# Will this change to a Trainium2 kernel pass its check?

The kernel runs 3 model parts in a row (unet, mamba780, pythia1b) on the 8 cores of one Trainium2 chip. It is written with Tile and Bass and kept as a source tree under src/, which a build step joins into one file. The check builds it, runs it in the instruction-level simulator with the race detector on, and compares the outputs with a reference. The source before the change passes.

## The change

~~~diff
--- a/src/common/vectors.py
+++ b/src/common/vectors.py
@@ -10,13 +10,13 @@
     ("dtc", "const", 4576, (96, 5), F32),
     ("vm", "const", 4608, (128, 19), F32),
     ("vp", "const", 4704, (128, 80), F32),
-    ("vrow_t", "w_pythia", 36864, (4, 512), BF),
-    ("vrow_p", "w_pythia", 38144, (80, 128), BF),
-    ("vrow_g", "w_pythia", 38400, (3, 128), BF),
-    ("vrow_h", "w_pythia", 38656, (6, 128), BF),
-    ("dtsrc", "w_pythia", 38912, (3, 6), BF),
-    ("dtrow", "w_pythia", 38944, (3, 96), BF),
-    ("headsel", "w_pythia", 39168, (6, 3, 128), F32),
+    ("vrow_t", "w_pythia", 65536, (4, 512), BF),
+    ("vrow_p", "w_pythia", 66560, (80, 128), BF),
+    ("vrow_g", "w_pythia", 66816, (3, 128), BF),
+    ("vrow_h", "w_pythia", 67072, (6, 128), BF),
+    ("dtsrc", "w_pythia", 67328, (3, 6), BF),
+    ("dtrow", "w_pythia", 67360, (3, 96), BF),
+    ("headsel", "w_pythia", 67584, (6, 3, 128), F32),
 ]
 UNET = ("g_r1", "b_r1", "b_c1c", "time", "g_r2", "b_r2", "b_c2c", "g_at", "b_at", "b_o")
 HEAD = dict(bq_own=0, bk_own=1, bv_own=2, bq_sh=3, bk_sh=4, bv_sh=5)
--- a/src/loads.py
+++ b/src/loads.py
@@ -36,15 +36,15 @@
                + [(s.wdb, s.wdb[:, 0:10, 96:128], rows(low[0:1280], 10)), (s.wdb, s.wdb[:, 10:12, 96:128], rows(low[1280:1536], 2))])
 def scores(k):
     s, i = k.s, k.i
-    return 10, repeated(s.wz, i["mamba780_w_z"][:, :], [(0, 5), (5, 10)])
+    return 8, (repeated(s.wz, i["mamba780_w_z"][:, :], [(0, 5), (5, 10)]) + by_chunk(s.pk, i["pythia1b_w_k"][:, :], 2) + by_chunk(s.pv, i["pythia1b_w_v"][:, :], 2))
 def keys(k):
-    return 13, cache(k.s.kn, k.i["pythia1b_k_past"])
+    return 15, cache(k.s.kn, k.i["pythia1b_k_past"])
+def proj(k):
+    return 2, by_chunk(k.s.po, k.i["pythia1b_w_o"][:, :], 2)
 def project(k):
-    return 7, by_chunk(k.s.wmo, k.i["mamba780_w_o"][:, :], 3) + by_chunk(k.s.pup, k.i["pythia1b_w_up"][:, :], 8)
+    return 4, by_chunk(k.s.wmo, k.i["mamba780_w_o"][:, :], 3) + by_chunk(k.s.pup, k.i["pythia1b_w_up"][:, :], 8)
 def tail(k):
-    return 2, by_chunk(k.s.pk, k.i["pythia1b_w_k"][:, :], 2)
-def tail_out(k):
-    return 4, by_chunk(k.s.pv, k.i["pythia1b_w_v"][:, :], 2)
+    return 15, cache(k.s.val, k.i["pythia1b_v_past"])
 def norm(k):
-    return 6, cache(k.s.val, k.i["pythia1b_v_past"]) + by_chunk(k.s.po, k.i["pythia1b_w_o"][:, :], 2) + by_chunk(k.s.pdown, k.i["pythia1b_w_down"][:, :], 8)
+    return 2, by_chunk(k.s.pdown, k.i["pythia1b_w_down"][:, :], 8)
 
--- a/src/mamba/output.py
+++ b/src/mamba/output.py
@@ -1,14 +1,13 @@
-from src.common import exchange, stream
+from src.common import exchange
 from src.common.types import OP, X
 from src.mamba.config import EPS, OUT, TAIL
 INNER = 3072
-def tail(k, loads):
+def tail(k):
     nc, s = k.nc, k.s
     with exchange.opened(k, [s.mg24all[:], s.ss24all[:]], 2) as cc:
         exchange.gather(k, cc, [(s.mg24all[:], s.mg24[:].rearrange("p n t -> p (n t)"), "R p f -> S p R f", None), (s.ss24all[:], s.ss24[:], "R p f -> S (R p) f", None)])
     done = {(k.pe, 2): [s.mg24all[:], s.ss24all[:], s.onesf[:], s.wmo[:]], (k.dve, 2): [s.y1t[:], s.r24[:], s.xres24[:], *k.whole(6, 7)], (k.pool, 1): [s.r24[:], s.mhalf[:]]}
     with k.tc.tile_critical(name="mamba_tail_out", done=done):
-        stream.issue(k, done, loads, [(k.pe, 1)])
         for c in range(24):
             m = nc.tensor.matmul(k.bank(6, TAIL, OUT), lhsT=s.mg24all[:, c // 3, TAIL * (c % 3) : TAIL * (c % 3) + TAIL], rhs=s.wmo[:, c, :], start=c == 0, stop=c == 23)
         m.then_inc(k.pe, 1)
@@ -19,29 +18,27 @@
         nc.gpsimd.tensor_tensor(s.r24[:, 1:2], s.r24[:, 0:1], s.mhalf[0:TAIL], OP.pow).then_inc(k.pool, 1)
         nc.vector.wait_ge(k.pool, 1)
         nc.vector.scalar_tensor_tensor(s.y1t[:], k.bank(6, TAIL, OUT), s.r24[:, 1:2], s.xres24[:], OP.mult, OP.add).then_inc(k.dve, 1)
-def everything(k):
+def scales(k):
     nc, s = k.nc, k.s
-    v = nc.vector
-    rows = [k.y1d[128 * tt : 128 * tt + 128, :] for tt in range(3)]
+    done = {(k.pool, 1): [s.r2[:], s.mhalf[:]], (k.dve, 2): [s.ssall[:], s.r2[:]]}
+    with k.tc.tile_critical(name="mamba_scales", done=done):
+        nc.vector.reduce_sum(s.r2[:, 0:3], s.ssall[:].rearrange("p r f -> p (r f)").rearrange("p (q t) -> p t q", t=3), axis=X).then_inc(k.dve, 1)
+        nc.vector.wait_ge(k.dve, 1)
+        nc.vector.tensor_scalar(s.r2[:, 0:3], s.r2[:, 0:3], 1.0 / INNER, EPS, OP.mult, OP.add).then_inc(k.dve, 1)
+        nc.gpsimd.wait_ge(k.dve, 2)
+        nc.gpsimd.tensor_tensor(s.r2[:, 3:6], s.r2[:, 0:3], s.mhalf[:].broadcast_to([128, 3]), OP.pow).then_inc(k.pool, 1)
+def block(k, tt):
+    nc, s = k.nc, k.s
+    rows, y = k.y1d[128 * tt : 128 * tt + 128, :], getattr(s, f"y1_{tt}")
     x = [s.mgall0, s.mgall1, s.mgall2]
-    with exchange.opened(k, rows, 3) as cc:
-        done = {(k.pe, 3): [*(m[:] for m in x), s.wmo[:]], (k.pool, 1): [s.r2[:], s.mhalf[:]], (k.dve, 5): [s.ssall[:], s.r2[:], s.xres[:], *k.whole(0, 2, 4)]}
-        for tt in range(3):
-            done[(k.dve, 3 + tt)] = done.get((k.dve, 3 + tt), []) + [getattr(s, f"y1_{tt}")[:]]
-        with k.tc.tile_critical(name="mamba_out", done=done):
-            v.reduce_sum(s.r2[:, 0:3], s.ssall[:].rearrange("p r f -> p (r f)").rearrange("p (q t) -> p t q", t=3), axis=X).then_inc(k.dve, 1)
-            v.wait_ge(k.dve, 1)
-            v.tensor_scalar(s.r2[:, 0:3], s.r2[:, 0:3], 1.0 / INNER, EPS, OP.mult, OP.add).then_inc(k.dve, 1)
-            nc.gpsimd.wait_ge(k.dve, 2)
-            nc.gpsimd.tensor_tensor(s.r2[:, 3:6], s.r2[:, 0:3], s.mhalf[:].broadcast_to([128, 3]), OP.pow).then_inc(k.pool, 1)
-            v.wait_ge(k.pool, 1)
-            for tt in range(3):
-                for c in range(24):
-                    m = nc.tensor.matmul(k.bank(2 * tt, 128, OUT), lhsT=x[c % 3][:, c // 3, 128 * tt : 128 * tt + 128], rhs=s.wmo[:, c, :], start=c == 0, stop=c == 23)
-                m.then_inc(k.pe, 1)
-                v.wait_ge(k.pe, tt + 1)
-                v.scalar_tensor_tensor(getattr(s, f"y1_{tt}")[:], k.bank(2 * tt, 128, OUT), s.r2[:, 3 + tt : 4 + tt], s.xres[:, tt, :], OP.mult, OP.add).then_inc(k.dve, 1)
-        exchange.gather(k, cc, [(rows[tt], getattr(s, f"y1_{tt}")[:], "R p c -> S p (R c)", None) for tt in range(3)])
-    for tt in range(3):
-        nc.sync.dma_start(out=k.o[1][128 * tt : 128 * tt + 128, :], in_=rows[tt])
+    with exchange.opened(k, [rows], 1) as cc:
+        done = {(k.pe, 1): [*(m[:] for m in x), s.wmo[:]], (k.dve, 1): [y[:], s.r2[:], s.xres[:], *k.whole(2 * (tt % 2))]}
+        with k.tc.tile_critical(name=f"mamba_out{tt}", done=done):
+            for c in range(24):
+                m = nc.tensor.matmul(k.bank(2 * (tt % 2), 128, OUT), lhsT=x[c % 3][:, c // 3, 128 * tt : 128 * tt + 128], rhs=s.wmo[:, c, :], start=c == 0, stop=c == 23)
+            m.then_inc(k.pe, 1)
+            nc.vector.wait_ge(k.pe, 1)
+            nc.vector.scalar_tensor_tensor(y[:], k.bank(2 * (tt % 2), 128, OUT), s.r2[:, 3 + tt : 4 + tt], s.xres[:, tt, :], OP.mult, OP.add).then_inc(k.dve, 1)
+        exchange.gather(k, cc, [(rows, y[:], "R p c -> S p (R c)", None)])
+    nc.sync.dma_start(out=k.o[1][128 * tt : 128 * tt + 128, :], in_=rows)
 
--- a/src/pythia/intake.py
+++ b/src/pythia/intake.py
@@ -28,7 +28,7 @@
         nc.gpsimd.tensor_tensor(s.lmv[:, 3:4], s.lmv[:, 2:3], s.mhalf[0:B], OP.pow).then_inc(k.pool, 1)
         v.wait_ge(k.pool, 1)
         v.tensor_scalar(s.pn[:], s.yg[:, 0:1536], s.lmv[:, 0:1], s.lmv[:, 3:4], OP.subtract, OP.mult).then_inc(k.dve, 1)
-        busy(k, 16, 6)
+        busy(k, 4, 6)
         nc.tensor.wait_ge(k.dve, 7)
         for c in range(12):
             m = nc.tensor.matmul(k.bank(5, 128, B, B * c), lhsT=s.pn[:, 128 * c : 128 * c + 128], rhs=s.ident[0:B, 0:B], start=True, stop=True)
--- a/src/schedule.py
+++ b/src/schedule.py
@@ -26,7 +26,7 @@
     steps.prepare(k)
     vectors.turn_pythia(k)
     m_in.prepare(k)
-    proj.output(k)
+    proj.output(k, loads.proj(k))
     m_pr.taps(k)
     cache.turn_keys(k, 0, 6, (6, 7))
 def mamba(k):
@@ -35,19 +35,22 @@
     m_in.local_moves(k)
     m_tail.tail(k, loads.tail(k))
     gates.gate(k, 0)
-    m_out.tail(k, loads.tail_out(k))
+    m_out.tail(k)
     p_in.receive(k)
-    cache.turn_keys(k, 6, 12, (6, 7))
     gates.gate(k, 1)
+def pythia(k):
+    p_in.norm(k, loads.norm(k))
     gates.gate(k, 2)
     gates.grams(k)
-def pythia(k):
-    p_in.norm(k, loads.norm(k))
-    k.nc.sync.dma_start(out=k.o[0][:, :], in_=k.y0d[:, 0:1280])
+    cache.turn_keys(k, 6, 12, (6, 7))
     ssd.mix(k)
     heads.heads(k)
     p_in.residual(k)
-    m_out.everything(k)
     p_out.down(k)
+    m_out.scales(k)
+    m_out.block(k, 0)
     p_out.finish(k)
+    m_out.block(k, 1)
+    m_out.block(k, 2)
+    k.nc.sync.dma_start(out=k.o[0][:, :], in_=k.y0d[:, 0:1280])
 
--- a/src/unet/attention.py
+++ b/src/unet/attention.py
@@ -51,9 +51,9 @@
         for tt in range(NT[h]):
             m = t.matmul(k.bank(BANKP[h], 64, 128, 128 * tt), lhsT=hd.tok[h][:, tt, :], rhs=s.ident[:], start=True, stop=True)
         m.then_inc(k.pe, 1)
-    values(0), values(1), first("s", 0, 0), first("s", 1, 0), first(0, 0, 1), turn("s"), first(0, 1, 2)
-    second("s", 0, 2), second("s", 1, 2), second("s", 2, 2), first(0, 2, 3), first(0, 3, 4), second("s", 3, 3), values(2)
-    first(1, 0, 5), first(1, 1, 6), turn(0), values(3)
+    values(0), values(1), busy(k, 8, 5), first("s", 0, 0), first("s", 1, 0), busy(k, 2, 5), first(0, 0, 1), busy(k, 2, 5)
+    turn("s"), first(0, 1, 2), busy(k, 2, 5), second("s", 0, 2), second("s", 1, 2), second("s", 2, 2), first(0, 2, 3), busy(k, 2, 6)
+    first(0, 3, 4), second("s", 3, 3), values(2), first(1, 0, 5), busy(k, 2, 6), first(1, 1, 6), busy(k, 1, 6), turn(0), values(3)
     second(0, 0, 7), second(0, 1, 7), second(0, 2, 7), mix("s"), first(1, 2, 7), second(0, 3, 9), first(1, 3, 8), back("s")
     mix(0), busy(k, 3, 6), turn(1), second(1, 0, 14), second(1, 1, 14), second(1, 2, 14), back(0), second(1, 3, 15), busy(k, 2, 6), mix(1), busy(k, 3, 6), back(1), busy(k, 6, 6)
 def scalar_engine(k, hd):
--- a/src/unet/proj.py
+++ b/src/unet/proj.py
@@ -1,9 +1,9 @@
-from src.common import exchange
+from src.common import exchange, stream
 from src.common.types import OP
 from src.common.vectors import UNET
 from src.common.warm import busy
 from src.unet.config import T
-def output(k):
+def output(k, loads):
     nc, s = k.nc, k.s
     t, v, a = nc.tensor, nc.vector, nc.scalar
     steps = [(s.wos[:, i, :], s.mixs_all[:].rearrange("p r f -> p (r f)")[:, i * T : i * T + T]) for i in range(4)]
@@ -13,6 +13,7 @@
         done = {(k.pe, 2): [s.wos[:], s.wo0[:], s.wo1[:], s.mixs_all[:], s.mix0_all[:], s.mix1_all[:]], (k.pe, 5): [s.qsel[:], s.pb[:], s.ident[:], s.ones[:], *k.whole(6)],
                 (k.dve, 1): [s.y0a[:]], (k.dve, 2): [s.y0b[:], s.x1a[:], s.x1b[:], s.uvec[:], *k.whole(0, 2)], (k.act, 3): [s.y0tok[:], s.pb[:], *k.whole(2, 4, 5)]}
         with k.tc.tile_critical(name="unet_proj", done=done):
+            stream.issue(k, done, loads, [(k.pe, 1)])
             for lo, hi in ((0, 4), (4, 12), (12, 20)):
                 if lo == 12:
                     busy(k, 12, 6)
~~~

## Review

The diff moves seven w_pythia tiles in src/common/vectors.py to offsets from 65536 upward and moves several loads. Which other tiles are placed under the names w_pythia or w_mamba, at which offsets and in which plan files?

~~~text
$ grep -rnE 'w_pythia|\("(wz|pk|pv|po|kn|val|wmo|pup|pdown|r2|y1_|xres|ssall|mgall|mg24all|y1t|wos|wo0|pn|yg)[a-z0-9_]*",' src
src/main.py:26:    k.y1d = nc.dram_tensor("y1_rows", [384, 1536], BF)
src/mamba/plan.py:3:    ("wz", "w_mamba", 0, (128, 12, 384), BF),
src/mamba/plan.py:4:    ("wmo", "w_mamba", 9216, (128, 24, 192), BF),
src/mamba/plan.py:9:    ("mgall0", "late", 0, (128, 8, 384), BF),
src/mamba/plan.py:10:    ("mgall1", "late", 6144, (128, 8, 384), BF),
src/mamba/plan.py:11:    ("mgall2", "w_mamba", 0, (128, 8, 384), BF),
src/mamba/plan.py:22:    ("xres", "act", 25344, (128, 3, 192), BF),
src/mamba/plan.py:36:    ("xres24", "late", 10240, (24, 192), BF),
src/mamba/plan.py:45:    ("mg24all", "act", 30240, (128, 8, 72), BF),
src/mamba/plan.py:47:    ("y1t", "act", 31488, (24, 192), BF),
src/mamba/plan.py:48:    ("r24", "act", 31872, (24, 2), F32),
src/mamba/plan.py:54:    ("ssall", "const", 9504, (128, 8, 9), F32),
src/mamba/plan.py:55:    ("r2", "act", 36160, (128, 6), F32),
src/pythia/plan.py:3:    ("pdown", "w_unet", 0, (128, 8, 2048), BF),
src/pythia/plan.py:4:    ("pq", "w_pythia", 0, (128, 16, 256), BF),
src/pythia/plan.py:5:    ("pk", "w_pythia", 8192, (128, 16, 256), BF),
src/pythia/plan.py:6:    ("pv", "w_pythia", 16384, (128, 16, 256), BF),
src/pythia/plan.py:7:    ("pup", "w_pythia", 24576, (128, 16, 1024), BF),
src/pythia/plan.py:8:    ("kn", "w_unet", 18432, (128, 24, 256), BF),
src/pythia/plan.py:9:    ("po", "w_pythia", 57344, (128, 2, 2048), BF),
src/pythia/plan.py:10:    ("kt", "w_pythia", 65536, (128, 2, 24, 128), BF),
src/pythia/plan.py:11:    ("val", "w_mamba", 18432, (128, 24, 256), BF),
src/pythia/plan.py:12:    ("yg", "const", 5184, (24, 2048), BF),
src/pythia/plan.py:18:    ("pn", "act", 36288, (24, 1536), BF),
src/pythia/plan.py:33:    ("up", "w_pythia", 0, (128, 8, 24), F32),
src/pythia/plan.py:34:    ("part", "w_pythia", 768, (128, 384), F32),
src/pythia/plan.py:35:    ("parts8", "w_pythia", 2304, (128, 8, 48), F32),
src/pythia/plan.py:36:    ("fsum", "w_pythia", 3840, (128, 48), F32),
src/pythia/plan.py:37:    ("xb", "w_pythia", 4064, (24, 256), F32),
src/pythia/plan.py:38:    ("bsl", "w_pythia", 5088, (24, 2, 256), BF),
src/pythia/plan.py:39:    ("xsl", "w_pythia", 6112, (24, 256), BF),
src/pythia/plan.py:40:    ("res", "w_pythia", 6624, (24, 256), BF),
src/pythia/plan.py:41:    ("out2", "w_pythia", 8192, (24, 2048), BF),
src/common/arena.py:7:    "w_pythia": (70816, 77824),
src/common/vectors.py:13:    ("vrow_t", "w_pythia", 36864, (4, 512), BF),
src/common/vectors.py:14:    ("vrow_p", "w_pythia", 38144, (80, 128), BF),
src/common/vectors.py:15:    ("vrow_g", "w_pythia", 38400, (3, 128), BF),
src/common/vectors.py:16:    ("vrow_h", "w_pythia", 38656, (6, 128), BF),
src/common/vectors.py:17:    ("dtsrc", "w_pythia", 38912, (3, 6), BF),
src/common/vectors.py:18:    ("dtrow", "w_pythia", 38944, (3, 96), BF),
(43 lines in all)
~~~

The result placed kt at w_pythia 65536, the new vrow_t offset, and placed pdown at w_unet 0 with kn at w_unet 18432, inside its 32768 bytes; the list was cut at 40 of 43 lines. How does src/common/arena.py, named there with the w_pythia bounds, place tiles and hand bytes on?

~~~text
$ cat -n src/common/arena.py | sed -n '1,75p'
1	from types import SimpleNamespace
2	from src.common.types import BF, F32, P
3	TOTAL = 212480
4	ZONES = {
5	    "w_unet": (0, 34560),
6	    "w_mamba": (34560, 36256),
7	    "w_pythia": (70816, 77824),
8	    "late": (148640, 12288),
9	    "const": (160928, 10752),
10	    "act": (171680, 40800),
11	}
12	SIZE = {BF: 2, F32: 4}
13	def width(shape, dtype):
14	    n = SIZE[dtype]
15	    for d in shape[1:]:
16	        n *= d
17	    return n
18	def place(nc, plans):
19	    nc.alloc_sbuf_tensor("slab_head", [P, 8], F32)
20	    base = nc.sbuf_base + (-nc.sbuf_base) % 128
21	    nc.alloc_sbuf_tensor("slab", [P, (TOTAL + 128) // 4], F32)
22	    s = SimpleNamespace()
23	    for name, zone, offset, shape, dtype in (row for plan in plans for row in plan):
24	        start, size = ZONES[zone]
25	        assert offset % 32 == 0 and offset + width(shape, dtype) <= size, (name, offset, width(shape, dtype), size)
26	        setattr(s, name, nc.alloc_sbuf_tensor_at(name, list(shape), dtype, offset=base + start + offset))
27	    return s
28	def banks(nc):
29	    out = []
30	    for b in (0, 2):
31	        pair = nc.alloc_psum_tensor(f"bank{b}", [P, 1024], F32)
32	        out += [(pair, 0), (pair, 512)]
33	    return out + [(nc.alloc_psum_tensor(f"bank{b}", [P, 512], F32), 0) for b in range(4, 8)]
~~~

arena.py lines 19 to 27 fix tiles at set addresses without slots, so overlaps such as pdown over kn (w_unet 0 to 32768 against 18432 to 30720) and vrow_t under kt depend on order alone. Where does src/schedule.py, named in the diff, put each load, turn_keys and vector turn?

~~~text
$ cat -n src/schedule.py | sed -n '1,56p'
1	from src import loads
2	from src.common import consts, stream, vectors
3	from src.mamba import gates, intake as m_in, output as m_out, project as m_pr, ssd, steps, tail as m_tail
4	from src.pythia import cache, heads, intake as p_in, output as p_out
5	from src.unet import attention as u_at, conv, intake as u_in, proj, qkv as u_qkv
6	def run(k):
7	    with k.tc.manual_schedule():
8	        unet(k)
9	        mamba(k)
10	        pythia(k)
11	def unet(k):
12	    stream.start(k, loads.start(k), vectors.residues(k), loads.first(k))
13	    consts.first(k)
14	    consts.second(k)
15	    k.read_index()
16	    stream.vectors(k, "unet_biases", vectors.heads(k), loads.second(k))
17	    u_in.intake(k)
18	    conv.first(k, loads.conv0(k), consts.third)
19	    stream.vectors(k, "mamba_vectors", vectors.mamba(k))
20	    vectors.turn_heads(k)
21	    conv.second(k, loads.conv1(k))
22	    stream.vectors(k, "pythia_vectors", vectors.pythia(k))
23	    u_qkv.project(k, loads.qkv(k))
24	    u_at.attend(k, loads.scores(k), loads.keys(k))
25	    vectors.turn_mamba(k)
26	    steps.prepare(k)
27	    vectors.turn_pythia(k)
28	    m_in.prepare(k)
29	    proj.output(k)
30	    m_pr.taps(k)
31	    cache.turn_keys(k, 0, 6, (6, 7))
32	def mamba(k):
33	    proj.send_rows(k)
34	    m_pr.project(k, loads.project(k))
35	    m_in.local_moves(k)
36	    m_tail.tail(k, loads.tail(k))
37	    gates.gate(k, 0)
38	    m_out.tail(k, loads.tail_out(k))
39	    p_in.receive(k)
40	    cache.turn_keys(k, 6, 12, (6, 7))
41	    gates.gate(k, 1)
42	    gates.gate(k, 2)
43	    gates.grams(k)
44	def pythia(k):
45	    p_in.norm(k, loads.norm(k))
46	    k.nc.sync.dma_start(out=k.o[0][:, :], in_=k.y0d[:, 0:1280])
47	    ssd.mix(k)
48	    heads.heads(k)
49	    p_in.residual(k)
50	    m_out.everything(k)
51	    p_out.down(k)
52	    p_out.finish(k)
~~~

schedule.py lines 31, 40 and 45 show the old order: turn_keys 6 to 12, then norm with its pdown load; the diff puts the load first. How does src/pythia/cache.py turn the keys: which part of kn, kt and banks does each call touch, and with which waits?

~~~text
$ grep -rnE '.*' src/pythia/cache.py
1:def turn_keys(k, first, last, banks):
2:    nc, s = k.nc, k.s
3:    n = last - first
4:    done = {(k.pe, n): [s.kn[:], s.ident[:]], (k.act, n - n // 2): [s.kt[:], *k.whole(banks[0])], (k.dve, n // 2): [s.kt[:], *k.whole(banks[1])]}
5:    with k.tc.tile_critical(name=f"pythia_keys{first}", done=done):
6:        for i in range(n):
7:            g = first + i
8:            if i >= 2:
9:                nc.tensor.wait_ge(k.dve if i % 2 else k.act, i // 2)
10:            for q in range(4):
11:                m = nc.tensor.matmul(k.bank(banks[i % 2], 128, 128, 128 * q), lhsT=s.kn[:, 2 * g + q // 2, 128 * (q % 2) : 128 * (q % 2) + 128], rhs=s.ident[:], start=True, stop=True)
12:            m.then_inc(k.pe, 1)
13:            src = k.bank(banks[i % 2]).rearrange("p (q e s) -> p e q s", q=2, e=2)
14:            if i % 2:
15:                nc.vector.wait_ge(k.pe, i + 1)
16:                nc.vector.tensor_copy(s.kt[:, :, 2 * g : 2 * g + 2, :], src).then_inc(k.dve, 1)
17:            else:
18:                nc.scalar.wait_ge(k.pe, i + 1)
19:                nc.scalar.copy(s.kt[:, :, 2 * g : 2 * g + 2, :], src).then_inc(k.act, 1)
~~~

cache.py line 11 shows that the call with 6 and 12 reads kn chunks 12 to 23, w_unet 24576 to 30720, where pdown chunks 6 and 7 would land. How does stream.issue, in src/common/stream.py by the imports in the diff, order a load against earlier and later blocks, and what does the count mean?

~~~text
$ grep -rnE '.*' src/common/stream.py
1:SLOTS = 16
2:DEPTH = 3
3:def issue(k, done, loads, gate=()):
4:    first, units = loads
5:    for sem, value in gate:
6:        k.nc.sync.wait_ge(sem, value)
7:    for n, (tensor, dst, src) in enumerate(units):
8:        if n >= DEPTH:
9:            k.nc.sync.wait_ge(k.ring[(first + n - DEPTH) % SLOTS], 16)
10:        k.nc.sync.dma_start(out=dst, in_=src).then_inc(k.ring[(first + n) % SLOTS], 16)
11:        done[(k.ring[(first + n) % SLOTS], 16)] = [tensor[:]]
12:def together(k, done, slot, tensor, parts, queue):
13:    for dst, src in parts:
14:        queue.dma_start(out=dst, in_=src).then_inc(k.small[slot], 16)
15:    done[(k.small[slot], 16 * len(parts))] = [tensor[:]]
16:def vectors(k, name, loads, more=(0, [])):
17:    done = {}
18:    with k.tc.tile_critical(name=name, done=done):
19:        issue(k, done, more)
20:        for slot, tensor, parts in loads:
21:            together(k, done, slot, tensor, parts, k.nc.sync)
22:def start(k, x, first, weights):
23:    done = {}
24:    with k.tc.tile_critical(name="first_loads", done=done):
25:        issue(k, done, x)
26:        for slot, tensor, parts in first:
27:            together(k, done, slot, tensor, parts, k.nc.scalar)
28:        issue(k, done, weights, [(k.small[slot], 16 * len(parts))])
~~~

stream.py lines 7 to 11 issue each unit on sync three deep into a ring of 16 semaphores counted to 16, and leave the landed tile in done. Which tiles and slots do the loads in src/loads.py, the file in the diff, use, and where does qkv, keys or scores end before norm?

~~~text
$ cat -n src/loads.py | sed -n '1,50p'
1	def rows(src, c):
2	    return src.rearrange("(p c) n -> p c n", c=c)
3	def taps(w, src):
4	    return [(w, w[:, j], rows(src[j], 10)) for j in (1, 0, 2)]
5	def attention(k, n, own, sh):
6	    src, w = k.i["unet_w_" + n], k.s.wqkv
7	    return [(w, w[:, :, own : own + 128], rows(k.own(src[:, :], 128), 10)), (w, w[:, :, sh : sh + 64], rows(k.shared(src[:, :]), 10))]
8	def repeated(w, src, cuts):
9	    main = rows(src[0:1280], 10)
10	    return [(w, w[:, lo:hi, :], main[:, lo:hi, :]) for lo, hi in cuts] + [(w, w[:, 10:12, :], rows(src[1280:1536], 2))]
11	def by_chunk(w, src, n):
12	    chunks = src.rearrange("(c p) n -> p c n", p=128)
13	    step = chunks.shape[1] // n
14	    return [(w, w[:, step * i : step * i + step, :], chunks[:, step * i : step * i + step, :]) for i in range(n)]
15	def cache(w, src):
16	    by_position = src[:, 0].rearrange("b s e -> s b e")
17	    return [(w, w[:, b : b + 8, :], by_position[:, b : b + 8, :]) for b in (0, 8, 16)]
18	def start(k):
19	    return 0, [(k.s.xt, k.s.xt[:], k.i["unet_x"][:, :].rearrange("(a p) c -> p a c", p=128))]
20	def first(k):
21	    return 1, taps(k.s.wc1, k.i["unet_w_c1"])
22	def second(k):
23	    return 4, attention(k, "q", 0, 256)[0:1] + attention(k, "k", 128, 320)[0:1]
24	def conv0(k):
25	    return 6, taps(k.s.wc2, k.i["unet_w_c2"]) + attention(k, "q", 0, 256)[1:] + attention(k, "k", 128, 320)[1:] + attention(k, "v", 384, 512)[0:1]
26	def conv1(k):
27	    s, out = k.s, k.i["unet_w_o"]
28	    by_head = out[0:1024, :].rearrange("(r h p) n -> h p r n", h=2, p=64)
29	    return 12, (attention(k, "v", 384, 512)[1:] + [(s.wos, s.wos[:], out[1024:1280, :].rearrange("(i p) n -> p i n", p=64)), (s.wo0, s.wo0[:], by_head[0]), (s.wo1, s.wo1[:], by_head[1])]
30	                + by_chunk(k.s.pq, k.i["pythia1b_w_q"][:, :], 2))
31	def qkv(k):
32	    s, i = k.s, k.i
33	    u, half = i["mamba780_w_u"], [(0, 5), (5, 10)]
34	    low = u[:, k.low()]
35	    return 2, (repeated(s.wdt, i["mamba780_w_dt"][:, :], [(0, 10)]) + repeated(s.wu, k.own(u[:, :], 384), half)
36	               + [(s.wdb, s.wdb[:, 0:10, 96:128], rows(low[0:1280], 10)), (s.wdb, s.wdb[:, 10:12, 96:128], rows(low[1280:1536], 2))])
37	def scores(k):
38	    s, i = k.s, k.i
39	    return 10, repeated(s.wz, i["mamba780_w_z"][:, :], [(0, 5), (5, 10)])
40	def keys(k):
41	    return 13, cache(k.s.kn, k.i["pythia1b_k_past"])
42	def project(k):
43	    return 7, by_chunk(k.s.wmo, k.i["mamba780_w_o"][:, :], 3) + by_chunk(k.s.pup, k.i["pythia1b_w_up"][:, :], 8)
44	def tail(k):
45	    return 2, by_chunk(k.s.pk, k.i["pythia1b_w_k"][:, :], 2)
46	def tail_out(k):
47	    return 4, by_chunk(k.s.pv, k.i["pythia1b_w_v"][:, :], 2)
48	def norm(k):
49	    return 6, cache(k.s.val, k.i["pythia1b_v_past"]) + by_chunk(k.s.po, k.i["pythia1b_w_o"][:, :], 2) + by_chunk(k.s.pdown, k.i["pythia1b_w_down"][:, :], 8)
~~~

The stream.py lines show that a load writes its tile from the block that issues it. What else does src/pythia/intake.py, changed by the diff at busy, place in norm: where is the pdown load issued, and which waits stand ahead of it on sync?

~~~text
$ cat -n src/pythia/intake.py | sed -n '1,60p'
1	import concourse.bass as bass
2	from src.common import exchange, stream
3	from src.common.types import OP
4	from src.common.vectors import COLS
5	from src.common.warm import busy
6	from src.pythia.config import B, EPS
7	def receive(k):
8	    s = k.s
9	    dst = s.yg[:, 0:1536].rearrange("b (r f) -> b r f", r=8)
10	    with exchange.opened(k, [dst], 1) as cc:
11	        exchange.gather(k, cc, [(dst, s.y1t[:], "R p f -> S p R f", None)])
12	def norm(k, loads):
13	    nc, s = k.nc, k.s
14	    v = nc.vector
15	    used = [s.yg[:], s.lst[:], s.lmv[:], s.pn[:], s.hwa[:], s.hwm[:], s.vp[:]]
16	    done = {(k.pe, 1): [s.pn[:], s.ident[:], s.ones[:], *k.whole(6)], (k.dve, 10): [s.ha[:]], (k.dve, 14): [s.hm[:], *used, *k.whole(5)], (k.pool, 1): [s.lmv[:], s.mhalf[:]]}
17	    with k.tc.tile_critical(name="pythia_norm", done=done):
18	        stream.issue(k, done, loads, [(k.dve, 1)])
19	        for c in range(3):
20	            v.bn_stats(s.lst[:, c, :], s.yg[:, 512 * c : 512 * c + 512]).then_inc(k.dve, 1)
21	        v.wait_ge(k.dve, 1)
22	        v.tensor_copy(s.lst[:, 3, :], s.lst[:, 0, :]).then_inc(k.dve, 1)
23	        v.wait_ge(k.dve, 4)
24	        v.bn_aggr(s.lmv[:, 0:2], s.lst[:]).then_inc(k.dve, 1)
25	        v.wait_ge(k.dve, 5)
26	        v.tensor_scalar(s.lmv[:, 2:3], s.lmv[:, 1:2], EPS, None, OP.add).then_inc(k.dve, 1)
27	        nc.gpsimd.wait_ge(k.dve, 6)
28	        nc.gpsimd.tensor_tensor(s.lmv[:, 3:4], s.lmv[:, 2:3], s.mhalf[0:B], OP.pow).then_inc(k.pool, 1)
29	        v.wait_ge(k.pool, 1)
30	        v.tensor_scalar(s.pn[:], s.yg[:, 0:1536], s.lmv[:, 0:1], s.lmv[:, 3:4], OP.subtract, OP.mult).then_inc(k.dve, 1)
31	        busy(k, 16, 6)
32	        nc.tensor.wait_ge(k.dve, 7)
33	        for c in range(12):
34	            m = nc.tensor.matmul(k.bank(5, 128, B, B * c), lhsT=s.pn[:, 128 * c : 128 * c + 128], rhs=s.ident[0:B, 0:B], start=True, stop=True)
35	        m.then_inc(k.pe, 1)
36	        v.wait_ge(k.pe, 1)
37	        turned = k.bank(5, 128, 12 * B).rearrange("p (c b) -> p c b", b=B)
38	        for n, (dst, hw, g, b) in enumerate(((s.ha, s.hwa, "g_a", "b_a"), (s.hm, s.hwm, "g_m", "b_m"))):
39	            g0, b0 = COLS[g][0], COLS[b][0]
40	            for lo, hi in ((0, 12), (12, 16)):
41	                v.tensor_tensor(hw[:, lo:hi, :], turned[:, 0 : hi - lo, :], s.vp[:, g0 + lo : g0 + hi].unsqueeze(2).broadcast_to([128, hi - lo, B]), OP.mult).then_inc(k.dve, 1)
42	            v.wait_ge(k.dve, 9 + 3 * n)
43	            v.tensor_tensor(dst[:], hw[:], s.vp[:, b0 : b0 + 16].unsqueeze(2).broadcast_to([128, 16, B]), OP.add).then_inc(k.dve, 1)
44	        v.tensor_copy(s.yg[:, 1536:2048], s.yg[:, 0:512]).then_inc(k.dve, 1)
45	def residual(k):
46	    nc, s = k.nc, k.s
47	    for n, name in enumerate(("b_o", "b_down")):
48	        nc.sync.dma_start(out=s.bsl[:, n, :], in_=k.i["pythia1b_" + name][:].unsqueeze(0).broadcast_to([B, 256]))
49	    nc.sync.dma_start(out=s.xsl[:], in_=s.yg[:, bass.ds(k.pid * 256, 256)])
50	    with k.tc.tile_critical(name="pythia_residual", done={(k.dve, 2): [s.xb[:], s.bsl[:], s.xsl[:]]}):
51	        nc.vector.tensor_tensor(s.xb[:], s.bsl[:, 0, :], s.bsl[:, 1, :], OP.add).then_inc(k.dve, 1)
52	        nc.vector.wait_ge(k.dve, 1)
53	        nc.vector.tensor_tensor(s.xb[:], s.xb[:], s.xsl[:], OP.add).then_inc(k.dve, 1)
~~~

loads.py line 49 and intake.py line 18 put the pdown load in norm behind a wait on dve 1 and, from the fourth unit on, the ring waits of stream.py line 9, so the norm block writes over kn. Does src/mamba/plan.py, shown by the first result, put a tile that gates still uses under val (w_mamba 18432) or mgall2?

~~~text
$ grep -rnE '.*' src/mamba/plan.py
1:from src.common.types import BF, F32
2:TENSORS = [
3:    ("wz", "w_mamba", 0, (128, 12, 384), BF),
4:    ("wmo", "w_mamba", 9216, (128, 24, 192), BF),
5:    ("wu", "w_mamba", 18432, (128, 12, 384), BF),
6:    ("wdt", "w_mamba", 33024, (128, 12, 6), BF),
7:    ("wdb", "w_mamba", 33184, (128, 12, 128), BF),
8:    *[(f"xf{n}", "late", 2560 + 1536 * n, (128, 2, 384), BF) for n in range(5)],
9:    ("mgall0", "late", 0, (128, 8, 384), BF),
10:    ("mgall1", "late", 6144, (128, 8, 384), BF),
11:    ("mgall2", "w_mamba", 0, (128, 8, 384), BF),
12:    ("xg", "act", 0, (128, 12, 384), BF),
13:    ("sel5", "w_unet", 15616, (26, 5, 128), BF),
14:    ("act3", "act", 10752, (128, 3, 384), BF),
15:    ("bcall", "w_unet", 4096, (32, 8, 384), BF),
16:    ("gate", "act", 14592, (128, 3, 384), BF),
17:    ("rbc", "act", 16896, (128, 384), F32),
18:    ("parts", "act", 18432, (96, 384), BF),
19:    ("vdt", "act", 19200, (128, 3, 384), BF),
20:    ("gt", "act", 21504, (128, 768), BF),
21:    *[(f"mloc{n}", "act", 23040 + 768 * n, (128, 384), BF) for n in range(3)],
22:    ("xres", "act", 25344, (128, 3, 192), BF),
23:    *[(f"y1_{n}", "act", 26496 + 384 * n, (128, 192), BF) for n in range(3)],
24:    ("u", "act", 27648, (128, 3, 400), BF),
25:    ("ub", "act", 30048, (128, 400), BF),
26:    ("bcl", "act", 30848, (32, 384), BF),
27:    ("sq", "act", 31648, (128, 4, 384), BF),
28:    ("dtv", "act", 34720, (96, 384), F32),
29:    ("run", "act", 36256, (96, 384), F32),
30:    ("rem", "act", 37792, (96, 384), F32),
31:    ("hi", "act", 39328, (96, 384), BF),
32:    ("rt", "act", 40096, (128, 8), F32),
33:    ("dtt", "act", 40128, (128, 3, 6), F32),
34:    ("pexp", "act", 40224, (96, 6, 24), BF),
35:    ("gate24", "act", 40512, (128, 3, 24), F32),
36:    ("xres24", "late", 10240, (24, 192), BF),
37:    ("ones96", "late", 10624, (96, 384), F32),
38:    ("g24", "act", 27648, (128, 3, 24), BF),
39:    ("ex24", "act", 27808, (128, 3, 6, 24), BF),
40:    ("m24", "act", 28672, (128, 3, 6, 24), BF),
(56 lines in all)
~~~

mamba/plan.py lines 13 and 15 put sel5 at w_unet 15616 and bcall at w_unet 4096 to 10240, both inside pdown; line 5 shows wu under val, and the print stopped at line 40 of 56. Does src/mamba/gates.py, whose gate 2 and grams the diff moves behind norm, still read them or wz?

~~~text
$ cat -n src/mamba/gates.py | sed -n '1,50p'
1	from src.common.types import FN
2	from src.mamba.config import CHUNKS, ORDER, PAIRS, T
3	def gate(k, n):
4	    nc, s = k.nc, k.s
5	    done = {(k.pe, 1): [s.wz[:], s.xg[:]], (k.dve, 1): [s.rbc[:], *k.whole(2)], (k.act, 1): [s.gate[:], s.wtmp[:]]}
6	    with k.tc.tile_critical(name=f"mamba_gate{n}", done=done):
7	        for i, c in enumerate(ORDER):
8	            m = nc.tensor.matmul(k.bank(2 + n % 2, 128, T), lhsT=s.wz[:, c, 128 * n : 128 * n + 128], rhs=s.xg[:, c, :], start=i == 0, stop=i == CHUNKS - 1)
9	        m.then_inc(k.pe, 1)
10	        nc.vector.wait_ge(k.pe, 1)
11	        nc.vector.tensor_mul(s.wtmp[:], k.bank(2 + n % 2, 128, T), s.rbc[:]).then_inc(k.dve, 1)
12	        nc.scalar.wait_ge(k.dve, 1)
13	        nc.scalar.activation(s.gate[:, n, :], s.wtmp[:], FN.Silu).then_inc(k.act, 1)
14	def grams(k):
15	    nc, s = k.nc, k.s
16	    with k.tc.tile_critical(name="mamba_grams", done={(k.pe, 1): [s.bcall[:]], (k.act, 1): [s.gt[:], *k.whole(0)]}):
17	        for b, at, n in PAIRS:
18	            for q in range(4):
19	                m = nc.tensor.matmul(k.bank(0, 128, n, at), lhsT=s.bcall[:, q, 128 * b : 128 * b + 128], rhs=s.bcall[:, 4 + q, T - n : T], start=q == 0, stop=q == 3)
20	        m.then_inc(k.pe, 1)
21	        nc.scalar.wait_ge(k.pe, 1)
22	        nc.scalar.copy(s.gt[:], k.bank(0, 128, 768)).then_inc(k.act, 1)
~~~

gates.py line 19 reads bcall in grams, and lines 8 and 13 read wz and write gate; so pdown overwrites bcall before grams and kn before turn_keys 6. Which text in lib/concourse says how the simulator treats a read of bytes last written through another tensor?

~~~text
$ grep -rnE '(stale|overwritten|clobber|uninit|unwritten|another tensor|different tensor|not written|never written|last writer|owner).*' lib/concourse
(library or docs, not printed)
~~~

The lines shown gave no answer. Does docs/ tell how a check treats SBUF bytes read through one tensor after another tensor wrote them?

~~~text
$ grep -rnE '(unwritten|uninitiali[sz]ed|never written|NaN|shadow|another tensor|other tensor|overlap[a-z]* (tensor|alloc|memory|bytes)|same (bytes|memory|address)|alloc_sbuf_tensor_at|stale|dead tensor).*' docs
(library or docs, not printed)
~~~

That grep pointed to docs/trainium-docs/programming-models/02-tile.md line 154: for sections with done=, tensors that alloc_sbuf_tensor_at put on shared bytes under different names count as aliases, and Tile keeps accesses to them in order both in the code around a body and where a body begins or ends. It did not show what a check does with such a read. Scores also restarts at ring slot 8, which qkv's seven units from 2 end on. What order does Tile give aliases and reused semaphores of done blocks?

~~~text
$ cat -n docs/trainium-docs/programming-models/02-tile.md | sed -n '136,188p'
(library or docs, not printed)
~~~

02-tile.md lines 153 to 157 showed, for sections with done=, that such aliases are kept in order, in the code around a body and where it begins or ends, as overlapping parts of a single tensor would be, and that this core's increment of a listed semaphore is held until the section before has reached its count; they did not say how a check reports a read of replaced bytes. The open points are vrow and headsel readers after turn_keys 0, and pk and pv beneath earlier tiles.

## Verdict

1. The diff moves grams, gate 2 and turn_keys 6 to 12 behind p_in.norm. In schedule.py, lines 40 to 45 ran turn_keys, gates and grams first, then norm.
2. norm issues pdown (loads.py line 49; intake.py line 18). pdown fills w_unet 0 to 32768 (128 x 8 x 2048 BF; pythia/plan.py line 3).
3. bcall lies at w_unet 4096 to 10240 (4096 + 8 x 384 x 2; mamba/plan.py line 15). gates.py line 19 reads it in grams, now after pdown. kn lies at 18432 (pythia/plan.py line 8); cache.py line 11 with g 6 to 11 reads chunks 12 to 23, bytes 24576 to 30720, also after pdown.
4. arena.py line 26 fixes the addresses. At the edges of sections with done=, Tile keeps accesses to tensors so placed over the same bytes under different names in order, as for overlapping parts of a single tensor (02-tile.md line 154), so grams and turn_keys wait for pdown instead of preceding it: ordered, hence likely no race or cycle, but the bytes are pdown's. Neither tile has a new load in the diff.
5. Scores restarts at ring slot 8, used last by qkv (2 + 6). For a semaphore listed in done=, Tile holds this core's increment until the section before has reached its count (02-tile.md line 157), so this likely costs only time.
6. vrow_t to headsel now lie under kt (65536 onward). Readers after turn_keys 0 were not read: open, as are the tiles under early pk and pv.
7. The weightiest risk fires: grams reads pdown bytes as bcall, then turn_keys reads them as kn. That is a bad read.

Forecast: bad read.

## The check

~~~text
tile_stack_unet_mamba780_pythia1b.py: 35 modules, 1559 lines
E   concourse.bass_interp.WorkerFailure: Worker process crashed during simulation: 1 (exit code 1), 2 (exit code 1), 3 (exit code 1), 4 (exit code 1), 5 (exit code 1), 6 (exit code 1), 7 (exit code 1), 8 (exit code 1)
E   Worker 1 raised RuntimeError: Attempt to read data for sbuf tensor timed_kernel/bcall_195 (id: 109) accessed memory that's potentially conflicting with
E     - timed_kernel/pdown_240 (debug: Some(OpDebugInfo(OpDebugInfoData { op_name: None, tensorizer_id: None, filename: Some("tile_stack_unet_mamba780_pythia1b.py"), lineno: Some(1378), bass_funcname: Some("common_arena__place"), kernel_name: Some("test_tile_stack_unet_mamba780_pythia1b:timed_kernel"), 
E    [len(self.mem_ids) = 192]
E   caused by RuntimeError: in instruction I-2358: OpDebugInfo(OpDebugInfoData { op_name: None, tensorizer_id: None, filename: Some("tile_stack_unet_mamba780_pythia1b.py"), lineno: Some(305), bass_funcname: Some("mamba_gates__grams"), kernel_name: Some("test_tile_stack_unet_mamba780_pythia1b:timed_kernel"), 
E   (The other workers' errors are in this exception's `raised`, and on stderr.)
1 failed
~~~

## Finding the cause

The output names bcall_195 read by mamba_gates__grams with pdown_240 in conflict, as the moved order brings about. The patch must also keep kn and whatever gate 2, grams and the second turn_keys share with norm. Which addresses do pdown, ha, hm, hwa, hwm, lst and other pythia tiles hold in the plan named before?

~~~text
$ cat -n src/pythia/plan.py | sed -n '1,45p'
1	from src.common.types import BF, F32
2	TENSORS = [
3	    ("pdown", "w_unet", 0, (128, 8, 2048), BF),
4	    ("pq", "w_pythia", 0, (128, 16, 256), BF),
5	    ("pk", "w_pythia", 8192, (128, 16, 256), BF),
6	    ("pv", "w_pythia", 16384, (128, 16, 256), BF),
7	    ("pup", "w_pythia", 24576, (128, 16, 1024), BF),
8	    ("kn", "w_unet", 18432, (128, 24, 256), BF),
9	    ("po", "w_pythia", 57344, (128, 2, 2048), BF),
10	    ("kt", "w_pythia", 65536, (128, 2, 24, 128), BF),
11	    ("val", "w_mamba", 18432, (128, 24, 256), BF),
12	    ("yg", "const", 5184, (24, 2048), BF),
13	    ("lst", "const", 9280, (24, 4, 6), F32),
14	    ("lmv", "const", 9376, (24, 4), F32),
15	    ("hwa", "w_mamba", 33184, (128, 16, 24), F32),
16	    ("ha", "w_mamba", 34720, (128, 16, 24), BF),
17	    ("hwm", "w_unet", 32768, (128, 16, 24), F32),
18	    ("pn", "act", 36288, (24, 1536), BF),
19	    ("hm", "act", 39360, (128, 16, 24), BF),
20	    ("qkv", "w_mamba", 30720, (128, 6, 24), F32),
21	    ("qb", "w_mamba", 31296, (128, 2, 24), BF),
22	    ("rtmp", "w_mamba", 31392, (128, 2, 24), F32),
23	    ("prod", "w_mamba", 31584, (128, 2, 24), F32),
24	    ("st", "w_mamba", 31776, (128, 24), F32),
25	    ("pex", "w_mamba", 31872, (24, 129), F32),
26	    ("pp", "w_mamba", 32416, (24, 130), BF),
27	    ("sm", "w_mamba", 32704, (24, 4), F32),
28	    ("ptk", "w_mamba", 32736, (128, 24), BF),
29	    ("dg", "w_mamba", 32800, (24, 24), BF),
30	    ("mixf", "w_mamba", 32864, (128, 2, 24), F32),
31	    ("mixk", "w_mamba", 33056, (128, 2, 24), BF),
32	    ("hid", "w_mamba", 33152, (128, 8, 24), BF),
33	    ("up", "w_pythia", 0, (128, 8, 24), F32),
34	    ("part", "w_pythia", 768, (128, 384), F32),
35	    ("parts8", "w_pythia", 2304, (128, 8, 48), F32),
36	    ("fsum", "w_pythia", 3840, (128, 48), F32),
37	    ("xb", "w_pythia", 4064, (24, 256), F32),
38	    ("bsl", "w_pythia", 5088, (24, 2, 256), BF),
39	    ("xsl", "w_pythia", 6112, (24, 256), BF),
40	    ("res", "w_pythia", 6624, (24, 256), BF),
41	    ("out2", "w_pythia", 8192, (24, 2048), BF),
42	]
~~~

The earlier print of the mamba plan stopped at line 40, so the place of wtmp, which gates.py line 13 uses, and of some other tiles stayed unseen. Which addresses do the tiles of its remaining lines hold, in particular wtmp and any tile in w_unet?

~~~text
$ cat -n src/mamba/plan.py | sed -n '38,57p'
38	    ("g24", "act", 27648, (128, 3, 24), BF),
39	    ("ex24", "act", 27808, (128, 3, 6, 24), BF),
40	    ("m24", "act", 28672, (128, 3, 6, 24), BF),
41	    ("w24", "act", 29536, (128, 3, 24), F32),
42	    ("q24", "act", 29824, (128, 3, 24), BF),
43	    ("mg24", "act", 29984, (128, 3, 24), BF),
44	    ("ss24", "act", 30144, (1, 24), F32),
45	    ("mg24all", "act", 30240, (128, 8, 72), BF),
46	    ("ss24all", "act", 31392, (8, 24), F32),
47	    ("y1t", "act", 31488, (24, 192), BF),
48	    ("r24", "act", 31872, (24, 2), F32),
49	    ("dx", "act", 27648, (128, 2, 768), BF),
50	    ("mm", "act", 30720, (128, 2, 768), BF),
51	    ("wtmp", "act", 33792, (128, 384), F32),
52	    ("msq", "act", 35328, (128, 384), BF),
53	    ("ssrow", "act", 36096, (128, 9), F32),
54	    ("ssall", "const", 9504, (128, 8, 9), F32),
55	    ("r2", "act", 36160, (128, 6), F32),
56	]
~~~

The plans show hid, ha and hm apart from what gate 2 and grams use, and put up, part, parts8 and out2 in w_pythia below 16384. Open since the review: do headsel, dtsrc, dtrow or the vrow tiles get read after the first turn_keys, which now writes kt on their bytes?

~~~text
$ grep -rnE 'headsel|dtsrc|dtrow|vrow_|"w_pythia"|"w_unet"' src
src/mamba/plan.py:13:    ("sel5", "w_unet", 15616, (26, 5, 128), BF),
src/mamba/plan.py:15:    ("bcall", "w_unet", 4096, (32, 8, 384), BF),
src/pythia/plan.py:3:    ("pdown", "w_unet", 0, (128, 8, 2048), BF),
src/pythia/plan.py:4:    ("pq", "w_pythia", 0, (128, 16, 256), BF),
src/pythia/plan.py:5:    ("pk", "w_pythia", 8192, (128, 16, 256), BF),
src/pythia/plan.py:6:    ("pv", "w_pythia", 16384, (128, 16, 256), BF),
src/pythia/plan.py:7:    ("pup", "w_pythia", 24576, (128, 16, 1024), BF),
src/pythia/plan.py:8:    ("kn", "w_unet", 18432, (128, 24, 256), BF),
src/pythia/plan.py:9:    ("po", "w_pythia", 57344, (128, 2, 2048), BF),
src/pythia/plan.py:10:    ("kt", "w_pythia", 65536, (128, 2, 24, 128), BF),
src/pythia/plan.py:17:    ("hwm", "w_unet", 32768, (128, 16, 24), F32),
src/pythia/plan.py:33:    ("up", "w_pythia", 0, (128, 8, 24), F32),
src/pythia/plan.py:34:    ("part", "w_pythia", 768, (128, 384), F32),
src/pythia/plan.py:35:    ("parts8", "w_pythia", 2304, (128, 8, 48), F32),
src/pythia/plan.py:36:    ("fsum", "w_pythia", 3840, (128, 48), F32),
src/pythia/plan.py:37:    ("xb", "w_pythia", 4064, (24, 256), F32),
src/pythia/plan.py:38:    ("bsl", "w_pythia", 5088, (24, 2, 256), BF),
src/pythia/plan.py:39:    ("xsl", "w_pythia", 6112, (24, 256), BF),
src/pythia/plan.py:40:    ("res", "w_pythia", 6624, (24, 256), BF),
src/pythia/plan.py:41:    ("out2", "w_pythia", 8192, (24, 2048), BF),
src/common/arena.py:5:    "w_unet": (0, 34560),
src/common/arena.py:7:    "w_pythia": (70816, 77824),
src/common/consts.py:39:    g.memset(s.vrow_h[:], 0.0)
src/common/consts.py:66:    g.memset(s.headsel[:], 0.0)
src/common/consts.py:67:    by_half = s.headsel[:].rearrange("h a (b e) -> h a b e", b=2)
src/common/consts.py:69:    g.memset(s.dtrow[:], 0.0)
src/common/consts.py:73:    g.memset(s.vrow_p[:], 0.0)
src/common/consts.py:74:    g.memset(s.vrow_t[:, 384:512], 0.0)
src/common/vectors.py:3:    ("vrow_u", "const", 3712, (10, 160), BF),
src/common/vectors.py:13:    ("vrow_t", "w_pythia", 65536, (4, 512), BF),
src/common/vectors.py:14:    ("vrow_p", "w_pythia", 66560, (80, 128), BF),
src/common/vectors.py:15:    ("vrow_g", "w_pythia", 66816, (3, 128), BF),
src/common/vectors.py:16:    ("vrow_h", "w_pythia", 67072, (6, 128), BF),
src/common/vectors.py:17:    ("dtsrc", "w_pythia", 67328, (3, 6), BF),
src/common/vectors.py:18:    ("dtrow", "w_pythia", 67360, (3, 96), BF),
src/common/vectors.py:19:    ("headsel", "w_pythia", 67584, (6, 3, 128), F32),
src/common/vectors.py:29:    return [(0, k.s.vrow_u, [(k.s.vrow_u[n : n + 1, :], src[:, :] if len(src.shape) == 2 else src[:].unsqueeze(0)) for n, src in enumerate(srcs)])]
src/common/vectors.py:34:            m = k.nc.tensor.matmul(k.bank(6, 128, 10, 16 * n)[32 * q : 32 * q + 32], lhsT=s.vrow_u[:, 4 if n else q : 160 : 5], rhs=s.ident[0:10, 0:10], start=True, stop=True)
src/common/vectors.py:40:            (2, s.vrow_h, [(s.vrow_h[n : n + 1, :], k.own(src, 128).unsqueeze(0)) for n, src in enumerate(srcs)]
src/common/vectors.py:41:             + [(s.vrow_h[n + 3 : n + 4, 0:64], k.shared(src).unsqueeze(0)) for n, src in enumerate(srcs)])]
(71 lines in all)
~~~

A second open point is pdown itself: which lines read pdown, so that a later load of it still comes before its reader, and which lines read bcall, kn or sel5?

~~~text
$ grep -rnE 's\.(pdown|bcall|kn|sel5|hwm|val|po)\b|def (down|finish|mix|heads)\b|stream\.(issue|vectors)' src
src/mamba/gates.py:16:    with k.tc.tile_critical(name="mamba_grams", done={(k.pe, 1): [s.bcall[:]], (k.act, 1): [s.gt[:], *k.whole(0)]}):
src/mamba/gates.py:19:                m = nc.tensor.matmul(k.bank(0, 128, n, at), lhsT=s.bcall[:, q, 128 * b : 128 * b + 128], rhs=s.bcall[:, 4 + q, T - n : T], start=q == 0, stop=q == 3)
src/mamba/intake.py:8:    g.memset(s.sel5[:], 0.0)
src/mamba/intake.py:9:    g.affine_select(out=s.sel5[:], in_=s.sel5[:], compare_op=OP.not_equal, fill=1.0, base=0, pattern=[[-1, 5], [1, 128]], channel_multiplier=-5)
src/mamba/intake.py:22:            m = k.nc.tensor.matmul(k.bank(n, 128, T), lhsT=k.s.sel5[:, a, :], rhs=chunk(k.s, 2 * a + n)[0:26], start=a == 0, stop=a == 4)
src/mamba/tail.py:10:    done = {(k.pe, 8): [*every, s.bcall[:], s.nsel[:], s.negmask[:], s.dtv[:], s.identf[:], *k.whole(0, 2, 4, 5, 6)], (k.act, 1): [s.ex24[:], *k.whole(4)],
src/mamba/tail.py:13:        stream.issue(k, done, loads)
src/mamba/tail.py:25:                m = t.matmul(k.bank(3, 128, TAIL, TAIL * b), lhsT=s.bcall[:, q, 128 * b : 128 * b + 128], rhs=s.bcall[:, 4 + q, CUT:T], start=q == 0, stop=q == 3)
src/mamba/project.py:91:    with exchange.opened(k, [s.bcall[:]], 1) as cc:
src/mamba/project.py:92:        done = {(k.pe, 24): [*x, s.sel5[:], s.wu[:], s.wz[:], s.wdb[:], s.dtap[:], s.btap[:], s.ones[:], s.identf[:], s.u[:], s.ub[:], s.sq[:], s.rt[:], s.xg[:], *k.whole(*range(8))],
src/mamba/project.py:97:            stream.issue(k, done, loads, [(k.dve, 10)])
src/mamba/project.py:101:        exchange.gather(k, cc, [(s.bcall[:], s.bcl[:], "R p f -> S p R f", None)])
src/mamba/ssd.py:63:def mix(k):
src/pythia/intake.py:15:    used = [s.yg[:], s.lst[:], s.lmv[:], s.pn[:], s.hwa[:], s.hwm[:], s.vp[:]]
src/pythia/intake.py:18:        stream.issue(k, done, loads, [(k.dve, 1)])
src/pythia/intake.py:38:        for n, (dst, hw, g, b) in enumerate(((s.ha, s.hwa, "g_a", "b_a"), (s.hm, s.hwm, "g_m", "b_m"))):
src/pythia/output.py:4:def down(k):
src/pythia/output.py:8:        done = {(k.pe, 1): [s.pdown[:], s.hid[:], s.po[:], s.mixk[:]], (k.dve, 1): [s.part[:], *k.whole(7)]}
src/pythia/output.py:12:                    t.matmul(k.bank(7, 128, B, B * n), lhsT=s.pdown[:, c, 128 * n : 128 * n + 128], rhs=s.hid[:, c, :], start=n == 0 and c == 0, stop=False, skip_group_check=True)
src/pythia/output.py:15:                    m = t.matmul(k.bank(7, 128, B, B * n), lhsT=s.po[:, e, 128 * n : 128 * n + 128], rhs=s.mixk[:, e, :], start=False, stop=e == 1, skip_group_check=True)
src/pythia/output.py:20:def finish(k):
src/pythia/cache.py:4:    done = {(k.pe, n): [s.kn[:], s.ident[:]], (k.act, n - n // 2): [s.kt[:], *k.whole(banks[0])], (k.dve, n // 2): [s.kt[:], *k.whole(banks[1])]}
src/pythia/cache.py:11:                m = nc.tensor.matmul(k.bank(banks[i % 2], 128, 128, 128 * q), lhsT=s.kn[:, 2 * g + q // 2, 128 * (q % 2) : 128 * (q % 2) + 128], rhs=s.ident[:], start=True, stop=True)
src/pythia/heads.py:45:            m = t.matmul(k.bank(6, 128, 1, B * e + b), lhsT=s.val[:, b, 128 * e : 128 * e + 128], rhs=s.ptk[:, b : b + 1], start=True, stop=True)
src/pythia/heads.py:83:def heads(k):
src/pythia/heads.py:87:            (k.pe, 9): [s.pswap[:], s.identf[:], s.ones[:], s.onesf[:], s.kt[:], s.val[:], *inner, *k.whole(5)],
src/schedule.py:16:    stream.vectors(k, "unet_biases", vectors.heads(k), loads.second(k))
src/schedule.py:19:    stream.vectors(k, "mamba_vectors", vectors.mamba(k))
src/schedule.py:22:    stream.vectors(k, "pythia_vectors", vectors.pythia(k))
src/common/vectors.py:36:def heads(k):
src/unet/proj.py:16:            stream.issue(k, done, loads, [(k.pe, 1)])
src/unet/conv.py:52:            stream.issue(k, done, loads, [(k.pe, 3)])
src/unet/attention.py:43:    def mix(h):
src/unet/attention.py:100:            stream.issue(k, done, loads, [(k.pe, 3)])
src/unet/attention.py:101:            stream.issue(k, done, behind, [(k.pe, 16)])
src/unet/qkv.py:14:        stream.issue(k, done, loads, [(k.pe, 1)])
src/loads.py:41:    return 15, cache(k.s.kn, k.i["pythia1b_k_past"])
src/loads.py:43:    return 2, by_chunk(k.s.po, k.i["pythia1b_w_o"][:, :], 2)
src/loads.py:47:    return 15, cache(k.s.val, k.i["pythia1b_v_past"])
src/loads.py:49:    return 2, by_chunk(k.s.pdown, k.i["pythia1b_w_down"][:, :], 8)
~~~

output.py line 12, in down, is a pdown reader, far behind grams and turn_keys, so the load may move behind both; bcall is also read in mamba/tail.py line 25, ahead. The headsel list was cut at 40 of 71 lines. Which lines outside plans and vectors.py use headsel, dtsrc, dtrow, vrow_p and vrow_t?

~~~text
$ grep -rnE 's\.(headsel|dtsrc|dtrow|vrow_t|vrow_p|vrow_g)\b' src
src/common/consts.py:66:    g.memset(s.headsel[:], 0.0)
src/common/consts.py:67:    by_half = s.headsel[:].rearrange("h a (b e) -> h a b e", b=2)
src/common/consts.py:69:    g.memset(s.dtrow[:], 0.0)
src/common/consts.py:73:    g.memset(s.vrow_p[:], 0.0)
src/common/consts.py:74:    g.memset(s.vrow_t[:, 384:512], 0.0)
src/common/vectors.py:48:    return [(3, s.vrow_t, [(s.vrow_t[:, 0:384], k.own(taps, 384)), (s.vrow_t[:, 480:512], taps[:, k.low()])]),
src/common/vectors.py:49:            (4, s.vrow_g, [(s.vrow_g[:], i["mamba780_g_o"][:].rearrange("(r c) -> r c", c=128))]),
src/common/vectors.py:50:            (5, s.dtsrc, [(s.dtsrc[n : n + 1, :], i["mamba780_" + name][:].unsqueeze(0)) for n, name in enumerate(("dt_bias", "a_log", "skip"))]),
src/common/vectors.py:56:        t.matmul(k.bank(6, 128, 4, 4 * n), lhsT=s.vrow_t[:, 128 * n : 128 * n + 128], rhs=s.ident[0:4, 0:4], start=True, stop=True)
src/common/vectors.py:57:    t.matmul(k.bank(6, 128, 3, G_O), lhsT=s.vrow_g[:], rhs=s.ident[0:3, 0:3], start=True, stop=True)
src/common/vectors.py:60:    nc.vector.tensor_copy(s.dtrow[:].rearrange("r (a b) -> r a b", a=3)[:, :, 0:6], s.dtsrc[:].unsqueeze(1).broadcast_to([3, 3, 6]))
src/common/vectors.py:61:    t.matmul(k.bank(6, 96, 3, 32), lhsT=s.dtrow[:], rhs=s.ident[0:3, 0:3], start=True, stop=True)
src/common/vectors.py:64:        t.matmul(k.bank(6, 128, 1, 40 + a), lhsT=s.headsel[:, a, :], rhs=s.dtc[0:6, 2:3], start=True, stop=True)
src/common/vectors.py:69:    return [(7, s.vrow_p, [(s.vrow_p[r : r + n, :], src[:].rearrange("(r c) -> r c", c=128)) for (r, n), src in rows]
src/common/vectors.py:70:             + [(s.vrow_p[COLS[n][0] : COLS[n][0] + 1, 0:32], i["pythia1b_" + n][:, :]) for n in ("cos", "sin")])]
src/common/vectors.py:74:    nc.tensor.matmul(k.bank(6, 128, 80), lhsT=s.vrow_p[:], rhs=s.ident[0:80, 0:80], start=True, stop=True)
~~~

The diff also puts p_out.down ahead of m_out.scales and m_out.block, with finish between blocks 0 and 1. Which banks and tiles do down and finish in src/pythia/output.py use, and does finish still read a bank that a block now writes?

~~~text
$ cat -n src/pythia/output.py | sed -n '1,45p'
1	from src.common import exchange
2	from src.common.types import OP, X
3	from src.pythia.config import B, UP
4	def down(k):
5	    nc, s = k.nc, k.s
6	    t, v = nc.tensor, nc.vector
7	    with exchange.opened(k, [s.parts8[:]], 1) as cc:
8	        done = {(k.pe, 1): [s.pdown[:], s.hid[:], s.po[:], s.mixk[:]], (k.dve, 1): [s.part[:], *k.whole(7)]}
9	        with k.tc.tile_critical(name="pythia_down", done=done):
10	            for n in range(16):
11	                for c in range(UP):
12	                    t.matmul(k.bank(7, 128, B, B * n), lhsT=s.pdown[:, c, 128 * n : 128 * n + 128], rhs=s.hid[:, c, :], start=n == 0 and c == 0, stop=False, skip_group_check=True)
13	            for n in range(16):
14	                for e in range(2):
15	                    m = t.matmul(k.bank(7, 128, B, B * n), lhsT=s.po[:, e, 128 * n : 128 * n + 128], rhs=s.mixk[:, e, :], start=False, stop=e == 1, skip_group_check=True)
16	            m.then_inc(k.pe, 1)
17	            v.wait_ge(k.pe, 1)
18	            v.tensor_copy(s.part[:], k.bank(7, 128, 16 * B)).then_inc(k.dve, 1)
19	        exchange.scatter(k, cc, [(s.parts8[:], s.part[:], "R p (S f) -> S p R f", None)])
20	def finish(k):
21	    nc, s = k.nc, k.s
22	    t, v = nc.tensor, nc.vector
23	    dst = s.out2[:].rearrange("b (r f) -> b r f", r=8)
24	    with exchange.opened(k, [dst], 1) as cc:
25	        done = {(k.pe, 1): [s.fsum[:], s.identf[:]], (k.dve, 2): [s.parts8[:], s.fsum[:], s.res[:], s.xb[:], *k.whole(5)]}
26	        with k.tc.tile_critical(name="pythia_sum", done=done):
27	            v.reduce_sum(s.fsum[:], s.parts8[:].rearrange("p r f -> p f r"), axis=X).then_inc(k.dve, 1)
28	            t.wait_ge(k.dve, 1)
29	            for n in range(2):
30	                m = t.matmul(k.bank(5, B, 128, 128 * n), lhsT=s.fsum[:, B * n : B * n + B], rhs=s.identf[:], start=True, stop=True)
31	            m.then_inc(k.pe, 1)
32	            v.wait_ge(k.pe, 1)
33	            v.tensor_tensor(s.res[:], k.bank(5, B, 256), s.xb[:], OP.add).then_inc(k.dve, 1)
34	        exchange.gather(k, cc, [(dst, s.res[:], "R p f -> S p R f", None)])
35	    nc.sync.dma_start(out=k.o[2][:, :], in_=s.out2[:])
~~~

vectors.py lines 40 to 74 and consts.py hold the users of the moved vrow and headsel tiles, so kt comes after them likely. Finish uses bank 5 and down bank 7, apart from block banks 0 and 2. Which unet tiles lie in w_pythia under the earlier pk and pv (8192 to 24576) or under 57344 upward?

~~~text
$ grep -rnE '"(w_pythia|w_mamba)"' src/unet
(nothing)
~~~

As to the way the load would be split: which lines define and use k.ring and k.small, so that a section which only issues loads with no vector loads is well formed?

~~~text
$ grep -rnE '\b(ring|small)\b' src
src/common/kit.py:7:        self.ring = [tc.alloc_semaphore(f"load{n}") for n in range(16)]
src/common/kit.py:8:        self.small = [tc.alloc_semaphore(f"small{n}") for n in range(8)]
src/common/stream.py:9:            k.nc.sync.wait_ge(k.ring[(first + n - DEPTH) % SLOTS], 16)
src/common/stream.py:10:        k.nc.sync.dma_start(out=dst, in_=src).then_inc(k.ring[(first + n) % SLOTS], 16)
src/common/stream.py:11:        done[(k.ring[(first + n) % SLOTS], 16)] = [tensor[:]]
src/common/stream.py:14:        queue.dma_start(out=dst, in_=src).then_inc(k.small[slot], 16)
src/common/stream.py:15:    done[(k.small[slot], 16 * len(parts))] = [tensor[:]]
src/common/stream.py:28:        issue(k, done, weights, [(k.small[slot], 16 * len(parts))])
~~~

No unet tile lies in w_pythia or w_mamba by that grep, and stream.vectors (stream.py lines 16 to 21) allows a section with loads alone through kit.py's ring. The change opens three exchanges of one part where one had three. How does src/common/exchange.py set up opened and gather, and may these follow each other?

~~~text
$ grep -rnE '.*' src/common/exchange.py
1:from contextlib import contextmanager
2:from src.common.types import GROUP
3:LOCAL = 3
4:@contextmanager
5:def opened(k, outs, pieces):
6:    with k.tc.collective(replica_groups=GROUP, shared_outs=outs, sems=pieces + LOCAL) as cc:
7:        yield cc
8:def exchange(k, cc, moves, form):
9:    left, incs = k.nc.gpsimd.remote_dma_broadcast_local_sem_inc, []
10:    for n, (out, in_, pattern, sizes) in enumerate(moves):
11:        mine = cc.sems[n % LOCAL - LOCAL]
12:        if n >= LOCAL:
13:            cc.wait_inc(mine, left, acquire_for_writing=[moves[n - LOCAL][1]], block_collective=True)
14:        incs.append(cc.remote_dma_broadcast_einops(out, in_, remote_sem=cc.sems[n], sizes=sizes, local_sem=mine, **{form: pattern}))
15:    for n in range(max(0, len(moves) - LOCAL), len(moves)):
16:        cc.wait_inc(cc.sems[n % LOCAL - LOCAL], left, acquire_for_writing=[moves[n][1]], block_collective=True)
17:    for n, inc in enumerate(incs):
18:        cc.wait_inc(cc.sems[n], inc, acquire=[moves[n][0]])
19:def gather(k, cc, moves):
20:    exchange(k, cc, moves, "repeat")
21:def scatter(k, cc, moves):
22:    exchange(k, cc, moves, "rearrange")
23:def channels(pieces, a, b, cols):
24:    rows = [a[32 * r : 32 * r + 32, 0:cols] for r in range(4)] + [b[:, 0:cols]]
25:    return [(pieces[r][:, :, 0:cols], rows[r], "R (p c) f -> S (R p) c f", dict(c=2, p=16)) for r in range(5)]
~~~

Which lines of the last output, beyond bcall and pdown, name a conflict, a warning or another tensor that the same run met?

~~~text
$ grep -rnE '(raised|potentially conflicting|Race|warning|WARN|Deadlock).{0,120}' check.log
33:RuntimeError: Attempt to read data for sbuf tensor timed_kernel/bcall_195 (id: 109) accessed memory that's potentially conflicting with
53:RuntimeError: Attempt to read data for sbuf tensor timed_kernel/bcall_195 (id: 109) accessed memory that's potentially conflicting with
73:RuntimeError: Attempt to read data for sbuf tensor timed_kernel/bcall_195 (id: 109) accessed memory that's potentially conflicting with
93:RuntimeError: Attempt to read data for sbuf tensor timed_kernel/bcall_195 (id: 109) accessed memory that's potentially conflicting with
113:RuntimeError: Attempt to read data for sbuf tensor timed_kernel/bcall_195 (id: 109) accessed memory that's potentially conflicting with
133:RuntimeError: Attempt to read data for sbuf tensor timed_kernel/bcall_195 (id: 109) accessed memory that's potentially conflicting with
153:RuntimeError: Attempt to read data for sbuf tensor timed_kernel/bcall_195 (id: 109) accessed memory that's potentially conflicting with
173:RuntimeError: Attempt to read data for sbuf tensor timed_kernel/bcall_195 (id: 109) accessed memory that's potentially conflicting with
190:E   Worker 1 raised RuntimeError: Attempt to read data for sbuf tensor timed_kernel/bcall_195 (id: 109) accessed memory that's potentially conflicting with
194:E   (The other workers' errors are in this exception's `raised`, and on stderr.)
~~~

exchange.py lines 5 to 18 showed that each opened exchange asks for pieces + 3 semaphores and calls wait_inc for its sends (with block_collective) and for its arrivals (with acquire=), so several may likely follow one another; check.log names bcall in each of its conflict lines. Does issuing pdown after grams and the second turn_keys, with norm kept early, let the kernel pass?

The message names mamba_gates__grams reading bcall (w_unet 4096 to 10240) on bytes last written through pdown (w_unet 0 to 32768). The change in schedule.py puts p_in.norm with loads.norm ahead of gates.grams and of cache.turn_keys(k, 6, 12, (6, 7)). intake.py line 18 issues pdown inside norm, which now stands ahead of grams, so pdown lands first and gates.py line 19 then reads weights in place of bcall. The second turn_keys would likely fail alike, since cache.py line 11 reads kn chunks 12 to 23, w_unet 24576 to 30720. The patch leaves norm, gate 2, grams and turn_keys in their new order and issues pdown in its own section behind turn_keys, ahead of its reader in p_out.down.

~~~diff
--- a/src/pythia/intake.py
+++ b/src/pythia/intake.py
@@ -1,5 +1,5 @@
 import concourse.bass as bass
-from src.common import exchange, stream
+from src.common import exchange
 from src.common.types import OP
 from src.common.vectors import COLS
 from src.common.warm import busy
@@ -9,13 +9,12 @@
     dst = s.yg[:, 0:1536].rearrange("b (r f) -> b r f", r=8)
     with exchange.opened(k, [dst], 1) as cc:
         exchange.gather(k, cc, [(dst, s.y1t[:], "R p f -> S p R f", None)])
-def norm(k, loads):
+def norm(k):
     nc, s = k.nc, k.s
     v = nc.vector
     used = [s.yg[:], s.lst[:], s.lmv[:], s.pn[:], s.hwa[:], s.hwm[:], s.vp[:]]
     done = {(k.pe, 1): [s.pn[:], s.ident[:], s.ones[:], *k.whole(6)], (k.dve, 10): [s.ha[:]], (k.dve, 14): [s.hm[:], *used, *k.whole(5)], (k.pool, 1): [s.lmv[:], s.mhalf[:]]}
     with k.tc.tile_critical(name="pythia_norm", done=done):
-        stream.issue(k, done, loads, [(k.dve, 1)])
         for c in range(3):
             v.bn_stats(s.lst[:, c, :], s.yg[:, 512 * c : 512 * c + 512]).then_inc(k.dve, 1)
         v.wait_ge(k.dve, 1)
--- a/src/schedule.py
+++ b/src/schedule.py
@@ -39,10 +39,11 @@
     p_in.receive(k)
     gates.gate(k, 1)
 def pythia(k):
-    p_in.norm(k, loads.norm(k))
+    p_in.norm(k)
     gates.gate(k, 2)
     gates.grams(k)
     cache.turn_keys(k, 6, 12, (6, 7))
+    stream.vectors(k, "pythia_down_load", [], loads.norm(k))
     ssd.mix(k)
     heads.heads(k)
     p_in.residual(k)
~~~

The kernel should build and pass: grams reads bcall and the second turn_keys reads kn before pdown overwrites either, and p_out.down still waits for pdown through the ring semaphores. The remaining risk is likely a later tile in the reordered output blocks.

~~~text
tile_stack_unet_mamba780_pythia1b.py: 35 modules, 1559 lines
Relative error of output 0 in the simulator: 3.061e-03
Relative error of output 1 in the simulator: 4.607e-03
Relative error of output 2 in the simulator: 5.397e-03
1 passed
~~~

The fix was run again with one part left out at a time (lines of the changed kernel):
- src/pythia/intake.py:2: not needed, the check passes without it.
- src/pythia/intake.py:12: needed; without it: E   TypeError: pythia_intake__norm() missing 1 required positional argument: 'loads'
- src/pythia/intake.py:18: needed; without it: E   NameError: name 'loads' is not defined
- src/schedule.py:42: needed; without it: E   TypeError: pythia_intake__norm() takes 1 positional argument but 2 were given
- src/schedule.py:46: needed; without it: E   concourse.bass_interp.WorkerFailure: Worker process crashed during simulation: 1 (exit code 1), 2 (exit code 1), 3 (exit code 1), 4 (exit code 1), 5 (exit code 1), 6 (exit code 1), 7 (exit code 1)

What is left of the fix, which passes:

~~~diff
--- a/src/pythia/intake.py
+++ b/src/pythia/intake.py
@@ -9,13 +9,12 @@
     dst = s.yg[:, 0:1536].rearrange("b (r f) -> b r f", r=8)
     with exchange.opened(k, [dst], 1) as cc:
         exchange.gather(k, cc, [(dst, s.y1t[:], "R p f -> S p R f", None)])
-def norm(k, loads):
+def norm(k):
     nc, s = k.nc, k.s
     v = nc.vector
     used = [s.yg[:], s.lst[:], s.lmv[:], s.pn[:], s.hwa[:], s.hwm[:], s.vp[:]]
     done = {(k.pe, 1): [s.pn[:], s.ident[:], s.ones[:], *k.whole(6)], (k.dve, 10): [s.ha[:]], (k.dve, 14): [s.hm[:], *used, *k.whole(5)], (k.pool, 1): [s.lmv[:], s.mhalf[:]]}
     with k.tc.tile_critical(name="pythia_norm", done=done):
-        stream.issue(k, done, loads, [(k.dve, 1)])
         for c in range(3):
             v.bn_stats(s.lst[:, c, :], s.yg[:, 512 * c : 512 * c + 512]).then_inc(k.dve, 1)
         v.wait_ge(k.dve, 1)
--- a/src/schedule.py
+++ b/src/schedule.py
@@ -39,10 +39,11 @@
     p_in.receive(k)
     gates.gate(k, 1)
 def pythia(k):
-    p_in.norm(k, loads.norm(k))
+    p_in.norm(k)
     gates.gate(k, 2)
     gates.grams(k)
     cache.turn_keys(k, 6, 12, (6, 7))
+    stream.vectors(k, "pythia_down_load", [], loads.norm(k))
     ssd.mix(k)
     heads.heads(k)
     p_in.residual(k)
~~~

## Why

In src/pythia/plan.py, pdown fills w_unet 0 to 32768, over bcall (4096 to 10240, src/mamba/plan.py) and kn (18432 to 30720). The change in src/schedule.py put p_in.norm, whose block issued the pdown load, ahead of gates.grams and the second turn_keys. Worker 1 stopped in mamba_gates__grams, reading bcall on bytes that pdown had written. With norm still early and the pdown load moved behind both, the check passed. That kn would have been hit too follows from the addresses and the order, but the runs do not isolate it, because the failing run stopped at grams.

In these runs the kernel failed with the pdown load ahead of grams and the second turn_keys, and held, before the change and after the fix, with it behind both.

Read before the verdict: src/common/arena.py:1-75, src/schedule.py:1-56, src/loads.py:1-50, src/pythia/intake.py:1-60, src/mamba/gates.py:1-50, docs/trainium-docs/programming-models/02-tile.md:136-188.
